# Will this change to a Trainium2 kernel pass its check?

The kernel runs 3 model parts in a row (switch, bloom560, glmedge) on the 8 cores of one Trainium2 chip. It is written with Tile and Bass and kept as a source tree under src/, which a build step joins into one file. The check builds it, runs it in the instruction-level simulator with the race detector on, and compares the outputs with a reference. The source before the change passes.

## The change

~~~diff
--- a/src/bloom/attend.py
+++ b/src/bloom/attend.py
@@ -2,7 +2,7 @@
 from src.common.exchange import Link
 from src.common.kinds import P
 from src.common.linear import evacuate
-ORDER = (1, 3, 2, 7, 6, 5, 4, 0)
+ORDER = (3, 2, 1, 7, 6, 5, 4, 0)
 def open_swap(env, b):
     b["mix_in"] = env.sb("bl_mix_in")
     b["swap"] = Link(env, [b["mix_in"][:]])
--- a/src/bloom/output.py
+++ b/src/bloom/output.py
@@ -4,8 +4,9 @@
 from src.common.order import rows_of
 PARTS = {"odd": (1, slice(0, HALF), slice(0, 1024))} | {n: (0, slice(HALF, P), cols) for n, cols in enumerate(COLS)}
 def clear(env, g):
-    g["y"] = env.sb("gl_y")
-    env.nc.gpsimd.memset(g["y"][:], 0.0)
+    g["y"], g["sum"] = [env.sb(f"gl_y{h}") for h in range(2)], []
+    for y in g["y"]:
+        env.nc.gpsimd.memset(y[:], 0.0)
 def home(env, b, name):
     parity, part, cols = PARTS[name]
     rows, of_rank = rows_of(b["y1_all"][:, :], parity)
@@ -17,18 +18,15 @@
     finish(env, b, False, COLS[0])
     b["link"].run(home(env, b, 0))
     store(env, b, "odd")
-def rest(env, b, marks):
-    sums(env, b, False, COLS[1])()
-    b["link"].run(swap(b, False, COLS[1]))
+def rest(env, b, beside, sends):
+    use = sums(env, b, False, COLS[1])
+    beside()
+    use()
+    b["link"].run(swap(b, False, COLS[1]), *sends())
     store(env, b, 0)
     finish(env, b, False, COLS[1])
     b["link"].run(home(env, b, 1))
-    for mark in marks:
-        mark()
-def last(env, b, g):
-    b["link"].run(b["link"].to_root(g["y"][:, :, :], [(lambda rank: g["y"][:, rank, :], g["sum"][:])]), b["link"].settle(
-        [b["pair"][:, 0].rearrange("p k t -> p (k t)"), b["theirs"][:], b["y1"][:], g["part"][:, :, :, :], g["sum"][:]]))
-    env.nc.sync.dma_start(out=env.outs[2][:, :].rearrange("t (r n) -> t r n", r=8), in_=g["y"][:, :, :])
-    store(env, b, 1)
-    b["link"].close()
+def settle(env, b, g):
+    return b["link"].settle([b["pair"][:, 0].rearrange("p k t -> p (k t)"), b["theirs"][:], b["y1"][:], g["part"][:, :, :, :],
+                             *(x[:] for x in g["sum"])])
 
--- a/src/bloom/plan.py
+++ b/src/bloom/plan.py
@@ -1,8 +1,8 @@
 from src.bloom.config import D, FH, KD, KF, KQ, SPAN
 from src.common.arena import Slot
 BL_SLOTS = [
-    Slot("bl_wq", (KQ, 128), "sw.proj", "bl.qkv"),
-    Slot("bl_wk", (KQ, 128), "sw.proj", "bl.qkv"),
+    Slot("bl_wq", (KQ, 128), "sw.proj", "bl.attn"),
+    Slot("bl_wk", (KQ, 128), "sw.proj", "bl.attn"),
     Slot("bl_wv", (KQ, 128), "sw.proj", "bl.attn"),
     Slot("bl_tail", (3, KQ, 128), "sw.norm", "bl.norm"),
     Slot("bl_ga", (2, KQ), "sw.norm", "bl.norm"),
--- a/src/bloom/project.py
+++ b/src/bloom/project.py
@@ -8,7 +8,7 @@
     b["pair"], b["from"], b["y1_all"] = env.sb("bl_pair"), env.sb("bl_from"), env.nc.dram_tensor("y1_all", [TOKENS, D], BF16)
     g["all"], g["parts"] = env.sb("gl_all"), env.sb("gl_parts")
     b["link"] = Link(env, [b["pair"][:, 1].rearrange("p k t -> p (k t)"), b["from"][:], g["all"][:], g["parts"][:, :, :, :],
-                           b["y1_all"][:, :], g["y"][:, :, :]], 13, tied=False, own=True)
+                           b["y1_all"][:, :], *(y[:, :, :] for y in g["y"])], 14, tied=False, own=True)
 def project_out(env, b):
     nc = env.nc
     x2, row = env.sb("bl_x2"), RowStats(env)
--- a/src/bloom/qkv.py
+++ b/src/bloom/qkv.py
@@ -26,8 +26,7 @@
 class Projections:
     def __init__(self, env, b):
         self.env, self.nc, self.b = env, env.nc, b
-        self.ps = {("k", 1): env.ps("wide", [P, 1024], F32)[:, 0:512], ("q", 1): env.ps("low", [P, 512], F32)[:]}
-        self.ps |= {(name, 0): env.ps("half", [P, 512], F32)[:] for name in "qk"}
+        self.ps = {(name, n): env.ps("low" if n else "half", [P, 512], F32)[:] for n in range(2) for name in "qk"}
         self.vs = [env.ps("mid", [P, 4, P], F32) for _ in range(2)]
     def rows(self, name, part, n):
         for k in range(*PARTS[part]):
@@ -55,18 +54,24 @@
         for n in range(2):
             for name in "qk":
                 p.rows(name, part, n)
-            p.values(part, n)
+        p.values(part, 0)
     p.rows("q", last, 0)
     p.rows("k", last, 0)
     p.copy_q(0, 0, "dve")
     p.copy_k(0)
     p.copy_q(0, 1, "dve")
-    p.rows("k", last, 1)
-    p.copy_k(1)
-    p.rows("q", last, 1)
-    def turn(n):
+    def values(n):
+        if n:
+            for part in range(last):
+                p.values(part, n)
         p.values(last, n)
         evacuate(env, b["v"][n][:], p.vs[n][:], "act")
-        p.copy_q(1, n, "act")
-    return [lambda: turn(0), lambda: turn(1)]
+    def keys():
+        p.rows("k", last, 1)
+        p.copy_k(1)
+    def queries():
+        p.rows("q", last, 1)
+        for head in range(2):
+            p.copy_q(1, head, "act")
+    return [lambda: values(0), lambda: (values(1), keys()), queries]
 
--- a/src/common/attention.py
+++ b/src/common/attention.py
@@ -30,7 +30,7 @@
             return
         unit = self.units[i][1]
         ps = self.s_ps[i] = self.env.ps("wide", [P, 1024], F32)
-        if unit.width < 640:
+        if unit.width < 640 and i > len(self.units) // 2:
             self.nc.tensor.matmul(ps[:, 0:256], lhsT=self.env.consts.ident[:], rhs=self.env.consts.warm[:, 0:256],
                                   start=True, stop=True)
         for n in range(0, unit.width, 512):
--- a/src/common/exchange.py
+++ b/src/common/exchange.py
@@ -1,7 +1,7 @@
 from concourse.bass import Dst, RemoteDMATransfer, Src
 from src.common.kinds import GROUPS
 from src.common.routes import ARMS, CROSSING, ENGINE_PAIRS, FAN_ENGINES, arms, engines_between, rank_of, reach
-RING = 15
+RING = 16
 class Link:
     def __init__(self, env, buffers, count=1, stream=None, tied=True, own=False):
         self.env = env
--- a/src/glm/down.py
+++ b/src/glm/down.py
@@ -1,22 +1,23 @@
 from src.common.kinds import F32, P
 from src.common.linear import evacuate
-from src.glm.config import KF, OUT
+from src.glm.config import HALF_D, KF, OUT
 from src.glm.hidden import flip
 def down(env, g, half_done):
-    nc = env.nc
-    g["part"], g["hid_t"] = env.sb("gl_part"), [env.sb(f"gl_hid_t{n}") for n in range(2)]
-    flip(env, g, 0)
-    for n in range(4):
-        h, cores = n // 2, slice(n % 2 * 4, n % 2 * 4 + 4)
-        ps = env.ps("low" if n % 2 else "mid", [P, 4, OUT // 2], F32)
-        for k in range(KF):
-            if n == 0 and k == KF // 2:
-                flip(env, g, 1)
+    g["part"] = env.sb("gl_part")
+    def products(ps, h, n, ks):
+        for k in ks:
             w = env.w["gl_down"][:, k, :] if k < 4 else env.w["gl_down_late"][:, k - 4, :]
-            nc.tensor.matmul(ps[:], lhsT=g["hid_t"][k // 3][:, k % 3, :],
-                             rhs=w.rearrange("p (s h c) -> p s h c", s=8, h=2)[:, cores, h, :], start=k == 0,
-                             stop=k == KF - 1)
-        evacuate(env, g["part"][:, h, cores, :], ps[:], "act" if n % 2 else "dve")
-        if n == 1:
-            half_done()
+            at = h * HALF_D + n * (HALF_D // 2)
+            env.nc.tensor.matmul(ps[:].rearrange("p s c -> p (s c)"), lhsT=g["hid_t"][k // 3][:, k % 3, :],
+                                 rhs=w[:, at:at + HALF_D // 2], start=k == 0, stop=k == KF - 1)
+    for h in range(2):
+        ps = [env.ps(bank, [P, 4, OUT // 2], F32) for bank in ("mid", "low")]
+        for ks in (range(3), range(3, KF)) if h == 0 else (range(KF),):
+            for n in range(2):
+                products(ps[n], h, n, ks)
+                if h == n == 0 and ks.start == 0:
+                    flip(env, g, 1)
+        for n, on in enumerate(("dve", "act")):
+            evacuate(env, g["part"][:, h, n * 4:n * 4 + 4, :], ps[n][:], on)
+        half_done(h)
 
--- a/src/glm/hidden.py
+++ b/src/glm/hidden.py
@@ -13,15 +13,18 @@
     for n in range(2):
         for name in ("gate", "up"):
             product(name, n, range(4))
-    hid = g["hid"] = env.sb("gl_hid")
+    hid, g["hid_t"] = env.sb("gl_hid"), [env.sb(f"gl_hid_t{n}") for n in range(2)]
+    g["hid"] = hid
     for n in range(2):
-        for name in ("gate", "up"):
-            product(name, n, range(4, 8))
+        product("gate", n, range(4, 8))
+        if n:
+            flip(env, g, 0)
+        product("up", n, range(4, 8))
         act, part = env.sb("gl_act"), slice(n * HALF, (n + 1) * HALF)
         nc.scalar.activation(out=act[:], in_=ps["gate", n][:], func=ACT.Silu, scale=g["scale"][:])
         nc.vector.scalar_tensor_tensor(out=hid[:, part], in0=ps["up", n][:], scalar=g["scale"][:], in1=act[:],
                                        op0=ALU.mult, op1=ALU.mult)
 def flip(env, g, n):
     flipped = transpose_blocks(env, "wide", g["hid"][:, n * HALF:(n + 1) * HALF], KF // 2)
-    evacuate(env, g["hid_t"][n][:], flipped[:], "dve" if n else "act")
+    evacuate(env, g["hid_t"][n][:], flipped[:], "dve")
 
--- a/src/glm/output.py
+++ b/src/glm/output.py
@@ -1,15 +1,18 @@
 import concourse.bass as bass
 from src.common.kinds import ALU, F32, P
 from src.common.linear import accumulate
-from src.glm.config import OUT
+from src.glm.config import HALF_D, OUT
 def spread(env, b, g, h):
     part = g["part"][:, h, :, :].rearrange("p s c -> p (s c)")
     return b["link"].broadcast(g["parts"][:, h, :, :], part, "rearrange", "R p (S n) -> S p R n")
-def total(env, g):
-    ps = env.ps("low", [P, 2, OUT // 2], F32)
-    for h in range(2):
-        accumulate(env, ps[:, h, :], ((env.consts.ident[:], g["parts"][:, h, r, :]) for r in range(8)))
-    g["sum"] = env.sb("gl_sum")
-    env.nc.vector.tensor_tensor(out=g["sum"][:], in0=ps[:].rearrange("p h c -> p (h c)"),
-                                in1=g["all"][:, bass.ds((env.pid & 3) * OUT, OUT)], op=ALU.add)
+def total(env, g, h):
+    ps, out = env.ps("mid" if h else "low", [P, OUT // 2], F32), env.sb(f"gl_sum{h}")
+    accumulate(env, ps[:], ((env.consts.ident[:], g["parts"][:, h, r, :]) for r in range(8)))
+    env.nc.vector.tensor_tensor(out=out[:], in0=ps[:], in1=g["all"][:, bass.ds(env.pid * (OUT // 2), OUT // 2)], op=ALU.add)
+    g["sum"].append(out)
+def home(env, b, g, h):
+    y = g["y"][h]
+    return b["link"].to_root(y[:, :, :], [(lambda rank: y[:, rank, :], g["sum"][h][:])])
+def store(env, g, h):
+    env.nc.sync.dma_start(out=env.outs[2][:, h * HALF_D:(h + 1) * HALF_D], in_=g["y"][h][:].rearrange("p r c -> p (r c)"))
 
--- a/src/glm/plan.py
+++ b/src/glm/plan.py
@@ -13,10 +13,10 @@
     *(Slot(f"gl_ht{half}", (4, 128), "gl.hidden", "gl.hidden") for half in range(2)),
     Slot("gl_act", (FC // 2,), "gl.hidden", "gl.hidden", "f32", bufs=2),
     Slot("gl_hid", (FC,), "gl.hidden", "gl.down"),
-    *(Slot(f"gl_hid_t{n}", (KF // 2, 128), "gl.down", "gl.down") for n in range(2)),
+    *(Slot(f"gl_hid_t{n}", (KF // 2, 128), "gl.hidden", "gl.down") for n in range(2)),
     Slot("gl_part", (2, 8, OUT // 2), "gl.down", "gl.out"),
     Slot("gl_parts", (2, 8, OUT // 2), "bl.proj", "gl.out"),
-    Slot("gl_sum", (OUT,), "gl.out", "gl.out"),
-    Slot("gl_y", (8, OUT), "bl.attn", "gl.out"),
+    *(Slot(f"gl_sum{h}", (OUT // 2,), "bl.last", "gl.out") for h in range(2)),
+    *(Slot(f"gl_y{h}", (8, OUT // 2), "bl.attn", "gl.out") for h in range(2)),
 ]
 
--- a/src/schedule.py
+++ b/src/schedule.py
@@ -134,11 +134,18 @@
     bl_output.even_half(env, b)
     env.enter("gl.down")
     marks = []
-    gl_down.down(env, g, lambda: marks.append(gl_output.spread(env, b, g, 0)))
-    marks.append(gl_output.spread(env, b, g, 1))
+    gl_down.down(env, g, lambda h: marks.append(gl_output.spread(env, b, g, h)))
     env.enter("bl.last")
-    bl_output.rest(env, b, marks)
+    def first_total():
+        marks[0]()
+        gl_output.total(env, g, 0)
+    bl_output.rest(env, b, first_total, lambda: [gl_output.home(env, b, g, 0)])
+    gl_output.store(env, g, 0)
     env.enter("gl.out")
-    gl_output.total(env, g)
-    bl_output.last(env, b, g)
+    marks[1]()
+    gl_output.total(env, g, 1)
+    b["link"].run(gl_output.home(env, b, g, 1), bl_output.settle(env, b, g))
+    gl_output.store(env, g, 1)
+    bl_output.store(env, b, 1)
+    b["link"].close()
 
~~~

## Review

The diff rewires the tail of src/schedule.py and makes the projections in src/bloom/qkv.py return three callables instead of two. Which lines of src/schedule.py enter the phases, consume the list from qkv and place the output calls?

~~~text
$ cat -n src/schedule.py | sed -n '74,151p'
74	    busiest.rounds()
75	    env.w.open("sw.proj", keep_warm(env, 5, "low"))
76	    spread(env, t["gm"], t["gm_row"], ("act", "act"))
77	    sw_route.load_most(env, t)
78	    sw_route.setup(env, t)
79	    keep_warm(env, 4)
80	    sw_project.project_out(env, t)
81	    sw_combine.first_tokens(env, t)
82	    sw_project.scale(env, t)
83	    bl_inputs.load_rows(env, b)
84	    env.vec.turn(LATE, late, "v_late")
85	    keep_warm(env, 10)
86	    sw_combine.more_rounds(env, t)
87	    keep_warm(env, 4)
88	    here = env.arrived(t["in"])
89	    env.w.open("experts", here)
90	    bl_inputs.load_folded(env, b, here)
91	    bl_inputs.load_wo(env, b)
92	    env.w.open("experts, late", here)
93	    sw_combine.first_round(env, t, lambda: bl_inputs.alibi(env, b))
94	    env.enter("sw.combine")
95	    bl_qkv.open_share(env, t, b)
96	    bl_inputs.fold_bias(env, b)
97	    env.w.open("gather", keep_warm(env, 2, "wide"))
98	    sw_combine.output(env, t, bl_norm.watch_first(env, t))
99	def bloom(env):
100	    t, b = env.t, env.b
101	    env.enter("bl.norm")
102	    bl_norm.first_norm(env, t, b)
103	    bl_qkv.share(env, b)
104	    bl_inputs.spread_rows(env, b)
105	    bl_inputs.fold_weights(env, b)
106	    bl_qkv.clear_queries(env, b)
107	    bl_qkv.also(env, b, lambda link: sw_combine.home(env, t, link))
108	    keep_warm(env, 14)
109	    env.enter("bl.qkv")
110	    rest_of_v = bl_qkv.project(env, b)
111	    bl_norm.residual(env, t, b)
112	    env.enter("bl.attn")
113	    bl_attend.open_swap(env, b)
114	    bl_output.clear(env, env.g)
115	    bl_attend.attend(env, b, rest_of_v)
116	    bl_attend.swap(env, b)
117	    env.enter("bl.proj")
118	    bl_project.open_link(env, b, env.g)
119	    env.w.open("bl.proj", keep_warm(env, 8))
120	    bl_project.project_out(env, b)
121	    env.enter("bl.hot")
122	    bl_mlp.odd_tokens(env, b)
123	    env.enter("bl.cold")
124	    b["use"] = bl_mlp.even_tokens(env, b)
125	def glm(env):
126	    b, g = env.b, env.g
127	    env.enter("gl.hidden")
128	    gl_prep.turn(env, g)
129	    b["use"]()
130	    b["link"].run(bl_mlp.swap(b, False, bl_mlp.COLS[0]), bl_output.home(env, b, "odd"))
131	    sw_combine.store(env, env.t)
132	    gl_prep.scales(env, g)
133	    gl_hidden.hidden(env, g)
134	    bl_output.even_half(env, b)
135	    env.enter("gl.down")
136	    marks = []
137	    gl_down.down(env, g, lambda: marks.append(gl_output.spread(env, b, g, 0)))
138	    marks.append(gl_output.spread(env, b, g, 1))
139	    env.enter("bl.last")
140	    bl_output.rest(env, b, marks)
141	    env.enter("gl.out")
142	    gl_output.total(env, g)
143	    bl_output.last(env, b, g)
~~~

Line 110 takes the list from bl_qkv.project, lines 112-115 enter bl.attn and hand it to bl_attend.attend; lines 125-143 show the old tail with rest and last. How does src/bloom/attend.py use ORDER, which the diff reorders, and the list rest_of_v?

~~~text
$ cat -n src/bloom/attend.py | sed -n '1,60p'
1	from src.common.attention import Group, Pipeline, Step, Unit
2	from src.common.exchange import Link
3	from src.common.kinds import P
4	from src.common.linear import evacuate
5	ORDER = (1, 3, 2, 7, 6, 5, 4, 0)
6	def open_swap(env, b):
7	    b["mix_in"] = env.sb("bl_mix_in")
8	    b["swap"] = Link(env, [b["mix_in"][:]])
9	def attend(env, b, extra):
10	    nc = env.nc
11	    mix_t = b["mix_t"] = env.sb("bl_mix_t")
12	    groups = (ORDER[0:4], ORDER[4:7], ORDER[7:8])
13	    def group_of(i):
14	        return next(n for n, tiles in enumerate(groups) if i in tiles)
15	    def flip(i):
16	        place = sorted(groups[group_of(i)]).index(i)
17	        def end(bank, mix, first, last):
18	            nc.tensor.matmul(bank[:, place, :], lhsT=mix[:], rhs=env.consts.placed[:], start=first, stop=last,
19	                             skip_group_check=True)
20	        return end
21	    def finish(n, first, last, on):
22	        at = sorted(groups[n]).index(first)
23	        return lambda bank: evacuate(env, mix_t[:, first:last + 1, :], bank[:, at:at + last - first + 1, :], on,
24	                                     bias=b["b_v"][:])
25	    def unit(i, head):
26	        part, first, width = slice(head * 64, head * 64 + 64), 896 - i * P, (i + 1) * P
27	        return Unit(b["q"][head][i // 4][:, i % 4 * P:(i % 4 + 1) * P], lambda n, w: b["k"][n][:, 0:w],
28	                    lambda j: b["v"][j // 4][:, j % 4, part], b["bias"][:, head, first:first + width], width, head,
29	                    "dve" if i in ORDER[6:] else "turns")
30	    made = [Group(4, {"a": finish(0, 1, 3, "dve"), "b": finish(0, 7, 7, "act")}), Group(3, {"a": finish(1, 4, 6, "act")}),
31	            Group(1, {"a": finish(2, 0, 0, "dve")})]
32	    steps = [Step([unit(i, 0), unit(i, 1)], flip(i), made[group_of(i)], "wide" if i in ORDER[6:] else "low") for i in ORDER]
33	    Pipeline(env, "bl", steps).run(extra, 14, [
34	        ("scores", 15), ("softmax", 14), ("softmax", 15), ("values", 11), ("flip", 13), ("copy", 12, "dve"), ("scale", 11),
35	        ("values", 12), ("invert", 13), ("copy", 13, "dve"), ("flip", 14), ("flip", 15), ("values", 13), ("end", 11),
36	        ("copy", 14, "dve"), ("copy", 15, "dve"), ("invert", 15), ("values", 14), ("values", 15), ("scale", 13), ("end", 13),
37	        ("finish", 13), ("scale", 15), ("end", 15), ("finish", 15)])
38	def swap(env, b):
39	    b["swap"].broadcast(b["mix_in"][:], b["mix_t"][:], "rearrange", "R p S t -> S p R t")()
40	    b["swap"].close()
~~~

ORDER fills groups and steps (lines 12, 32); line 33 passes the list as extra to Pipeline.run, and line 27 reads b["k"][n], line 28 b["v"][j // 4]. In src/common/attention.py, the file the diff also changes, which banks do scores, flip and values take?

~~~text
$ cat -n src/common/attention.py | sed -n '1,80p'
1	from dataclasses import dataclass
2	from typing import Any, Callable
3	from src.common.kinds import ACT, ALU, BF16, F32, P, bcast
4	HEAD = 64
5	@dataclass
6	class Unit:
7	    q: Any
8	    k: Callable
9	    v: Callable
10	    bias: Any
11	    width: int
12	    place: int = 0
13	    copy: str = "turns"
14	class Group:
15	    def __init__(self, size, finish: dict, bank="low"):
16	        self.size, self.finish, self.bank, self.ps, self.count = size, finish, bank, None, 0
17	class Step:
18	    def __init__(self, units, flip: Callable, group: Group, bank="low"):
19	        self.units, self.flip, self.group, self.bank = units, flip, group, bank
20	        self.out = self.total = self.inv = None
21	class Pipeline:
22	    def __init__(self, env, layer, steps):
23	        self.env, self.nc, self.layer, self.steps = env, env.nc, layer, steps
24	        self.units = [(step, unit) for step in steps for unit in step.units]
25	        self.s_ps, self.p, self.t_ps, self.pt = {}, {}, {}, {}
26	    def sb(self, name):
27	        return self.env.sb(f"{self.layer}_at_{name}")
28	    def scores(self, i):
29	        if i == len(self.units):
30	            return
31	        unit = self.units[i][1]
32	        ps = self.s_ps[i] = self.env.ps("wide", [P, 1024], F32)
33	        if unit.width < 640:
34	            self.nc.tensor.matmul(ps[:, 0:256], lhsT=self.env.consts.ident[:], rhs=self.env.consts.warm[:, 0:256],
35	                                  start=True, stop=True)
36	        for n in range(0, unit.width, 512):
37	            w = min(512, unit.width - n)
38	            mm = self.nc.tensor.matmul(ps[:, n:n + w], lhsT=unit.q, rhs=unit.k(n // 512, w), start=True, stop=True)
39	            if i == n == 0:
40	                self.env.w.open(f"{self.layer}.attn", mm)
41	    def softmax(self, i):
42	        step, unit = self.units[i]
43	        w, s, top = unit.width, self.sb("s"), self.sb("top")
44	        self.nc.vector.tensor_tensor_reduce(out=s[:, :w], in0=self.s_ps.pop(i)[:, :w], in1=unit.bias, scale=-1.0,
45	                                            scalar=3.0e38, op0=ALU.add, op1=ALU.min, accum_out=top[:])
46	        if step.total is None:
47	            step.total = self.sb("sum")
48	        p = self.p[i] = self.sb("p")
49	        self.nc.scalar.activation(out=p[:, :w], in_=s[:, :w], func=ACT.Exp, bias=top[:], scale=-1.0,
50	                                  accum_out=step.total[:, unit.place:unit.place + 1])
51	    def tiles(self, i):
52	        unit = self.units[i][1]
53	        tiles = unit.width // P
54	        return tiles, tiles if tiles < 4 or unit.copy == "dve" else (tiles + 1) // 2
55	    def flip(self, i):
56	        p, apart, (tiles, cut) = self.p.pop(i), self.units[i][1].copy == "apart", self.tiles(i)
57	        for on in ("act", "dve"):
58	            if on == "act" or apart:
59	                ps = self.env.ps("mid", [P, 8, P], BF16)
60	            self.t_ps[i, on] = ps
61	        for j in (*range(cut, tiles), *range(cut)) if apart else range(tiles):
62	            self.nc.tensor.transpose(self.t_ps[i, "dve" if j < cut else "act"][:, j, :], p[:, j * P:(j + 1) * P],
63	                                     self.env.consts.ident[:])
64	    def copy(self, i, on):
65	        (tiles, cut), ps = self.tiles(i), self.t_ps[i, on]
66	        if on == "dve":
67	            pt = self.pt[i, on] = self.sb("ptd" if cut <= 4 else "pt")
68	            self.nc.vector.tensor_copy(out=pt[:, :cut, :], in_=ps[:, :cut, :])
69	        elif cut < tiles:
70	            pt = self.pt[i, on] = self.sb("pta")
71	            self.nc.scalar.copy(out=pt[:, :tiles - cut, :], in_=ps[:, cut:tiles, :])
72	    def values(self, i):
73	        step, unit = self.units[i]
74	        if step.out is None:
75	            step.out = self.env.ps(step.bank, [P, len(step.units), HEAD], F32)
76	        tiles, cut = self.tiles(i)
77	        for j in range(tiles):
78	            pt = self.pt[i, "dve"][:, j, :] if j < cut else self.pt[i, "act"][:, j - cut, :]
79	            self.nc.tensor.matmul(step.out[:, unit.place, :], lhsT=pt, rhs=unit.v(j), start=j == 0, stop=j == tiles - 1)
80	    def last_of_step(self, i):
~~~

The same lines left open which banks and tiles the three new callables of the diff write. In src/bloom/qkv.py, how are the psum tiles, the weights bl_wq and bl_wk, and copy_q and copy_k laid out in the source before the change?

~~~text
$ cat -n src/bloom/qkv.py | sed -n '1,75p'
1	from src.bloom.config import KQ, NEW, TOKENS
2	from src.common.exchange import Link
3	from src.common.kinds import BF16, F32, P
4	from src.common.linear import evacuate
5	PARTS = ((0, 3), (3, 6))
6	def open_share(env, t, b):
7	    b["hall"] = [env.sb(f"bl_hall{part}") for part in range(len(PARTS))]
8	    t["y0_all"] = env.nc.dram_tensor("y0_all", [TOKENS, NEW], BF16)
9	    b["share"] = Link(env, [*(tile[:].rearrange("p r k t -> p r (k t)") for tile in b["hall"]), t["y0_all"][:, :],
10	                            b["wo"][1][:, :, :].rearrange("p c d -> p (c d)")], len(PARTS) + 2, stream="bloom")
11	def share(env, b):
12	    for mark in [b["share"].broadcast(tile[:].rearrange("p r k t -> p r (k t)"),
13	                                      b["ht"][:, first:last, :].rearrange("p k t -> p (k t)"), "repeat", "R p x -> S p R x")
14	                 for tile, (first, last) in zip(b["hall"], PARTS)]:
15	        mark()
16	def also(env, b, home):
17	    mine, theirs = (wo[:, :, :].rearrange("p c d -> p (c d)") for wo in b["wo"])
18	    b["share"].run(home(b["share"]), b["share"].to_peer(theirs, mine))
19	    b["share"].close()
20	    env.w.open("bl.qkv", env.note())
21	def clear_queries(env, b):
22	    b["q"] = [[env.sb(f"bl_q{head}{n}") for n in range(2)] for head in range(2)]
23	    for n in range(2):
24	        for head in range(2):
25	            env.nc.gpsimd.memset(b["q"][head][n][64 - head * 64:128 - head * 64, :], 0.0)
26	class Projections:
27	    def __init__(self, env, b):
28	        self.env, self.nc, self.b = env, env.nc, b
29	        self.ps = {("k", 1): env.ps("wide", [P, 1024], F32)[:, 0:512], ("q", 1): env.ps("low", [P, 512], F32)[:]}
30	        self.ps |= {(name, 0): env.ps("half", [P, 512], F32)[:] for name in "qk"}
31	        self.vs = [env.ps("mid", [P, 4, P], F32) for _ in range(2)]
32	    def rows(self, name, part, n):
33	        for k in range(*PARTS[part]):
34	            mm = self.nc.tensor.matmul(
35	                self.ps[name, n].rearrange("p (r t) -> p r t", r=4), lhsT=self.b["w" + name][:, k, :],
36	                rhs=self.b["hall"][part][:, n * 4:(n + 1) * 4, k - PARTS[part][0], :], start=k == 0, stop=k == KQ - 1)
37	        return mm
38	    def values(self, part, n):
39	        for i in range(4):
40	            for k in range(*PARTS[part]):
41	                self.nc.tensor.matmul(
42	                    self.vs[n][:, i, :], lhsT=self.b["hall"][part][:, 4 * n + i, k - PARTS[part][0], :],
43	                    rhs=self.b["wv"][:, k, :], start=k == i == 0, stop=k == KQ - 1 and i == 3, skip_group_check=True)
44	    def copy_q(self, n, head, on):
45	        mine = slice(head * 64, head * 64 + 64)
46	        evacuate(self.env, self.b["q"][head][n][mine, :], self.ps["q", n][mine, :], on, scale=0.125,
47	                 bias=self.b["b_q"][mine, :])
48	    def copy_k(self, n):
49	        evacuate(self.env, self.b["k"][n][:], self.ps["k", n], "act", bias=self.b["b_k"][:])
50	def project(env, b):
51	    for name in "kv":
52	        b[name] = [env.sb(f"bl_{name}{n}") for n in range(2)]
53	    p, last = Projections(env, b), len(PARTS) - 1
54	    for part in range(last):
55	        for n in range(2):
56	            for name in "qk":
57	                p.rows(name, part, n)
58	            p.values(part, n)
59	    p.rows("q", last, 0)
60	    p.rows("k", last, 0)
61	    p.copy_q(0, 0, "dve")
62	    p.copy_k(0)
63	    p.copy_q(0, 1, "dve")
64	    p.rows("k", last, 1)
65	    p.copy_k(1)
66	    p.rows("q", last, 1)
67	    def turn(n):
68	        p.values(last, n)
69	        evacuate(env, b["v"][n][:], p.vs[n][:], "act")
70	        p.copy_q(1, n, "act")
71	    return [lambda: turn(0), lambda: turn(1)]
~~~

Up to line 80 the printed lines do not show where extra is called; they show scores taking wide (line 32), flip taking mid (59), values taking step.bank (75). qkv.py holds mid for vs (31), and the diff puts q and k of half 1 into low. Which index calls each entry of extra?

~~~text
$ cat -n src/common/attention.py | sed -n '80,150p'
80	    def last_of_step(self, i):
81	        return 0 <= i < len(self.units) and self.units[i][0].units[-1] is self.units[i][1]
82	    def invert(self, i):
83	        if self.last_of_step(i):
84	            step, n = self.units[i][0], len(self.units[i][0].units)
85	            step.inv = self.sb("inv")
86	            self.nc.vector.reciprocal(out=step.inv[:, :n], in_=step.total[:, :n])
87	    def scale(self, i):
88	        if self.last_of_step(i):
89	            step, n = self.units[i][0], len(self.units[i][0].units)
90	            step.mix = self.sb("mix")
91	            self.nc.vector.tensor_tensor(out=step.mix[:, :n * HEAD].rearrange("p (n c) -> p n c", n=n), in0=step.out[:],
92	                                         in1=bcast(step.inv[:, :n], HEAD), op=ALU.mult)
93	    def end(self, i):
94	        if self.last_of_step(i):
95	            step, group = self.units[i][0], self.units[i][0].group
96	            if group.ps is None:
97	                group.ps = self.env.ps(group.bank, [P, group.size, P], F32)
98	            group.count += 1
99	            step.flip(group.ps, step.mix, group.count == 1, group.count == group.size)
100	            return group if group.count == group.size else None
101	    def finish(self, i, *names):
102	        group = self.units[i][0].group
103	        for name in names or group.finish:
104	            group.finish[name](group.ps)
105	    def run(self, extra, turns, tail):
106	        self.scores(0)
107	        for i in range(turns):
108	            self.scores(i + 1)
109	            self.softmax(i)
110	            if i < len(extra):
111	                extra[i]()
112	            self.invert(i - 2)
113	            if i >= 3:
114	                self.values(i - 3)
115	            if i >= 1:
116	                self.flip(i - 1)
117	            self.scale(i - 3)
118	            if i >= 1:
119	                self.copy(i - 1, "act")
120	            if i >= 2:
121	                self.copy(i - 2, "dve")
122	            if self.end(i - 4) and i + 1 < turns:
123	                self.finish(i - 4)
124	        for what, *args in tail:
125	            getattr(self, what)(*args)
~~~

The callables of the diff reach the reads of bl_hall (lines 36 and 42) and of bl_wq or bl_wk (line 35); the diff makes part 0 of the hall read inside the attention phase. What lifetimes and bufs are declared for hall, weights and the psum banks mid, low, half and wide, and where?

~~~text
$ grep -rnE 'bl_hall|bl_w[qkv]"|bl_mix|bl_[qkv]\{|bl_at_|bl_pair|gl_all|bl_from|"(half|mid|low|wide)": |Slot\(f?"gl_|Bank|PSUM|bufs=|^from src.*plan|sw_hid' src
src/bloom/project.py:8:    b["pair"], b["from"], b["y1_all"] = env.sb("bl_pair"), env.sb("bl_from"), env.nc.dram_tensor("y1_all", [TOKENS, D], BF16)
src/bloom/project.py:9:    g["all"], g["parts"] = env.sb("gl_all"), env.sb("gl_parts")
src/bloom/plan.py:4:    Slot("bl_wq", (KQ, 128), "sw.proj", "bl.qkv"),
src/bloom/plan.py:5:    Slot("bl_wk", (KQ, 128), "sw.proj", "bl.qkv"),
src/bloom/plan.py:6:    Slot("bl_wv", (KQ, 128), "sw.proj", "bl.attn"),
src/bloom/plan.py:14:    Slot("bl_fold", (KQ, 128), "bl.norm", "bl.norm", "f32", bufs=2),
src/bloom/plan.py:32:    *(Slot(f"bl_hall{part}", (8, KQ // 2, 128), "sw.proj", "bl.attn") for part in range(2)),
src/bloom/plan.py:33:    *(Slot(f"bl_q{head}{n}", (512,), "bl.norm", "bl.attn") for head in range(2) for n in range(2)),
src/bloom/plan.py:34:    *(Slot(f"bl_k{n}", (512,), "bl.qkv", "bl.attn") for n in range(2)),
src/bloom/plan.py:35:    *(Slot(f"bl_v{n}", (4, 128), "bl.qkv", "bl.attn") for n in range(2)),
src/bloom/plan.py:36:    Slot("bl_mix_t", (8, 128), "bl.attn", "bl.proj"),
src/bloom/plan.py:37:    Slot("bl_mix_in", (8, 128), "bl.attn", "bl.proj"),
src/bloom/plan.py:39:    Slot("bl_pair", (2, KD, 128), "bl.proj", "bl.cold"),
src/bloom/plan.py:42:    Slot("bl_from", (D,), "bl.proj", "gl.out"),
src/bloom/attend.py:7:    b["mix_in"] = env.sb("bl_mix_in")
src/bloom/attend.py:11:    mix_t = b["mix_t"] = env.sb("bl_mix_t")
src/bloom/qkv.py:7:    b["hall"] = [env.sb(f"bl_hall{part}") for part in range(len(PARTS))]
src/bloom/qkv.py:22:    b["q"] = [[env.sb(f"bl_q{head}{n}") for n in range(2)] for head in range(2)]
src/switch/experts.py:51:    t["hid"], t["back"] = env.sb("sw_hid"), [env.sb(f"sw_back{j}") for j in range(STACK)]
src/switch/plan.py:5:    Slot("sw_x", (D,), "sw.norm", "sw.norm", bufs=4),
src/switch/plan.py:6:    Slot("sw_sq", (D,), "sw.norm", "sw.norm", bufs=2),
src/switch/plan.py:7:    Slot("sw_ss", (2,), "sw.norm", "sw.norm", "f32", bufs=2),
src/switch/plan.py:8:    Slot("sw_xs", (D,), "sw.norm", "sw.norm", bufs=4),
src/switch/plan.py:10:    Slot("sw_raw_w", (KD, 192), "sw.norm", "sw.qkv", bufs=3),
src/switch/plan.py:28:    Slot("sw_sq2", (D // 2,), "sw.proj", "sw.proj", bufs=2),
src/switch/plan.py:51:    Slot("sw_hid", (KF, SLOT_COLS), "sw.proj", "sw.combine"),
src/switch/plan.py:52:    Slot("sw_act", (SLOT_COLS,), "sw.proj", "sw.combine", "f32", bufs=4),
src/schedule.py:8:from src.bloom.plan import BL_SLOTS
src/schedule.py:11:from src.common.plan import COMMON_SLOTS, attention_slots
src/schedule.py:18:from src.glm.plan import GL_SLOTS
src/schedule.py:26:from src.switch.plan import SW_SLOTS
src/common/arena.py:7:BANKS = {"wide": (0, 2, 2), "half": (2, 1, 2), "mid": (4, 1, 2), "low": (6, 1, 2), "lows": (6, 2, 1)}
src/common/arena.py:43:        self.pool = env.stack.enter_context(env.tc.tile_pool(name="arena", bufs=1))
src/common/arena.py:44:        self.banks = env.stack.enter_context(env.tc.psum_pool(name="banks", bufs=1))
src/common/arena.py:56:            [s.parts, *s.shape], self.types[s.dtype], name=f"{name}_{self.count}", tag=name, bufs=s.bufs,
src/common/arena.py:63:            shape, dtype, name=f"{name}_{self.count}", tag=name, bufs=bufs, offset=first * BANK_BYTES,
src/common/plan.py:9:    Slot("c_note", (1,), "sw.norm", "gl.out", bufs=2),
src/common/plan.py:23:        Slot(f"{layer}_at_s", (1024,), stage, stage, "f32", bufs=3),
src/common/plan.py:24:        Slot(f"{layer}_at_p", (1024,), stage, stage, bufs=3),
src/common/plan.py:25:        *(Slot(f"{layer}_at_pt{on}", (4, 128), stage, stage, bufs=3) for on in "ad"),
(62 lines in all)
~~~

Lines 108-111 call extra[i] after scores(i + 1), before values(i - 3) and flip(i - 1); arena.py line 7 puts half on banks 2-3, under the second wide buffer. The hazards are bl_wq and bl_wk memory, the wide bank in glm flip, Link ring counts and stale waits. How does src/common/arena.py place slots?

~~~text
$ cat -n src/common/arena.py | sed -n '1,78p'
1	from dataclasses import dataclass
2	from math import prod
3	from concourse import mybir
4	from src.common.kinds import BF16, F32, P
5	SBUF_BYTES = 212_863 // 32 * 32
6	SIZE = {"bf16": 2, "f32": 4, "i32": 4}
7	BANKS = {"wide": (0, 2, 2), "half": (2, 1, 2), "mid": (4, 1, 2), "low": (6, 1, 2), "lows": (6, 2, 1)}
8	BANK_BYTES = 2048
9	@dataclass
10	class Slot:
11	    name: str
12	    shape: tuple
13	    first: str
14	    last: str
15	    dtype: str = "bf16"
16	    bufs: int = 1
17	    parts: int = P
18	    @property
19	    def bytes(self):
20	        return -(-prod(self.shape) * SIZE[self.dtype] // 32) * 32
21	def place(slots, order):
22	    at = {stage: i for i, stage in enumerate(order)}
23	    spans = {s.name: (at[s.first], at[s.last]) for s in slots}
24	    assert len(spans) == len(slots), "two slots have one name"
25	    placed, offsets = [], {}
26	    for s in sorted(slots, key=lambda s: (spans[s.name][0] - spans[s.name][1], -s.bytes * s.bufs)):
27	        a, b = spans[s.name]
28	        taken = sorted((o, o + n) for o, n, c, d in placed if c <= b and a <= d)
29	        off = 0
30	        for lo, hi in taken:
31	            if off + s.bytes * s.bufs <= lo:
32	                break
33	            off = max(off, hi)
34	        assert off + s.bytes * s.bufs <= SBUF_BYTES, f"{s.name}: {off} + {s.bytes * s.bufs} bytes do not fit"
35	        placed.append((off, s.bytes * s.bufs, a, b))
36	        offsets[s.name] = off
37	    return offsets
38	class Arena:
39	    def __init__(self, env, slots, order):
40	        self.slots = {s.name: s for s in slots}
41	        self.offsets = place(slots, order)
42	        self.types = {"bf16": BF16, "f32": F32, "i32": mybir.dt.int32}
43	        self.pool = env.stack.enter_context(env.tc.tile_pool(name="arena", bufs=1))
44	        self.banks = env.stack.enter_context(env.tc.psum_pool(name="banks", bufs=1))
45	        self.order, self.now, self.count = list(order), 0, 0
46	    def enter(self, stage):
47	        self.now += 1
48	        assert self.order[self.now - 1] == stage, f"stage {stage} is out of order"
49	    def sbuf(self, name):
50	        s = self.slots[name]
51	        now = self.order[self.now - 1]
52	        live = self.order[self.order.index(s.first):self.order.index(s.last) + 1]
53	        assert now in live, f"{name} lives in {live}, not in {now}"
54	        self.count += 1
55	        return self.pool.tile(
56	            [s.parts, *s.shape], self.types[s.dtype], name=f"{name}_{self.count}", tag=name, bufs=s.bufs,
57	            offset=self.offsets[name])
58	    def psum(self, name, shape, dtype):
59	        first, banks, bufs = BANKS[name]
60	        self.count += 1
61	        assert prod(shape[1:]) * (4 if dtype == F32 else 2) <= banks * BANK_BYTES
62	        return self.banks.tile(
63	            shape, dtype, name=f"{name}_{self.count}", tag=name, bufs=bufs, offset=first * BANK_BYTES,
64	            padded_shape=[P, banks * BANK_BYTES // (4 if dtype == F32 else 2)] if len(shape) == 2 else None)
~~~

arena.py lines 26-36 place slots by inclusive stage spans and assert the fit; lines 58-64 give psum offsets with half inside wide, but those lines do not show how overlapping tags are ordered. The diff moves flip(0) into the middle of src/glm/hidden.py. Which banks hold gate and up there when flip takes wide?

~~~text
$ cat -n src/glm/hidden.py | sed -n '1,30p'
1	from src.common.kinds import ACT, ALU, F32, P
2	from src.common.linear import evacuate
3	from src.common.transpose import transpose_blocks
4	from src.glm.config import FC, KF, KH
5	HALF = FC // 2
6	def hidden(env, g):
7	    nc = env.nc
8	    ps = {(name, n): env.ps("low" if n else "mid", [P, HALF], F32) for n in range(2) for name in ("gate", "up")}
9	    def product(name, n, ks):
10	        for k in ks:
11	            nc.tensor.matmul(ps[name, n][:], lhsT=g["ht"][k // 4][:, k % 4, :],
12	                             rhs=env.w["gl_" + name][:, k, n * HALF:(n + 1) * HALF], start=k == 0, stop=k == KH - 1)
13	    for n in range(2):
14	        for name in ("gate", "up"):
15	            product(name, n, range(4))
16	    hid = g["hid"] = env.sb("gl_hid")
17	    for n in range(2):
18	        for name in ("gate", "up"):
19	            product(name, n, range(4, 8))
20	        act, part = env.sb("gl_act"), slice(n * HALF, (n + 1) * HALF)
21	        nc.scalar.activation(out=act[:], in_=ps["gate", n][:], func=ACT.Silu, scale=g["scale"][:])
22	        nc.vector.scalar_tensor_tensor(out=hid[:, part], in0=ps["up", n][:], scalar=g["scale"][:], in1=act[:],
23	                                       op0=ALU.mult, op1=ALU.mult)
24	def flip(env, g, n):
25	    flipped = transpose_blocks(env, "wide", g["hid"][:, n * HALF:(n + 1) * HALF], KF // 2)
26	    evacuate(env, g["hid_t"][n][:], flipped[:], "dve" if n else "act")
~~~

Line 8 of hidden.py answers: gate and up hold mid and low, so flip in wide meets neither. Two points from the diff stay open: copy_k(1), which reads b["b_k"], now runs in bl.attn, and total(0) takes low between sums and use in src/bloom/output.py. Which banks does sums hold?

~~~text
$ grep -rnE 'sums|env\.ps\(|b_k"|b_\{|b_q"|"b_|Slot\(f?"bl_(b|f|c|w|r)|yield|return|"(mid|low|half|wide)"|settle|\.run\(' src/bloom
src/bloom/norm.py:23:            return row.take(t["y0"][:, part])
src/bloom/norm.py:28:    return then
src/bloom/norm.py:34:    keep_warm(env, 12, "wide")
src/bloom/norm.py:35:    flipped = [turn_blocks(env, bank, xh[:, k:NEW], KQ // 2, KQ, env.consts.natural) for bank, k in (("mid", 0), ("low", KQ // 2))]
src/bloom/norm.py:46:    for half, bank in ((0, "mid"), (1, "low")):
src/bloom/output.py:1:from src.bloom.mlp import COLS, HALF, finish, sums, swap
src/bloom/output.py:12:    return b["link"].to_root(rows[:, cols], [(lambda rank: of_rank(rank)[:, cols], b["y1"][part, cols])])
src/bloom/output.py:18:    b["link"].run(home(env, b, 0))
src/bloom/output.py:21:    sums(env, b, False, COLS[1])()
src/bloom/output.py:22:    b["link"].run(swap(b, False, COLS[1]))
src/bloom/output.py:25:    b["link"].run(home(env, b, 1))
src/bloom/output.py:29:    b["link"].run(b["link"].to_root(g["y"][:, :, :], [(lambda rank: g["y"][:, rank, :], g["sum"][:])]), b["link"].settle(
src/bloom/inputs.py:18:    return [(first, rows(src, 0, [[run, P], [1, run]])),
src/bloom/inputs.py:38:    env.w.group([b["rows"]], [(b["rows"][0:1, i, :], rows(env.ins[f"bloom560_b_{name}"], 0, [[D, 1], [1, D]]))
src/bloom/inputs.py:46:    ps = env.ps("low", [P, 4], F32)
src/bloom/inputs.py:51:        bias = b["b_" + name] = env.sb("bl_b" + name)
src/bloom/inputs.py:53:    nc.vector.tensor_scalar(out=b["b_q"][:], in0=b["b_q"][:], scalar1=0.125, scalar2=None, op0=ALU.mult)
src/bloom/mlp.py:11:    bank = env.ps("low" if b["turn"] % 2 else "mid", [P, 2, HALF], F32)
src/bloom/mlp.py:16:    return lambda k: b["pair"][:, who, k, :].rearrange("p (a t) -> p a t", t=HALF)
src/bloom/mlp.py:19:    return lambda k: b["pair"][:, :, k, part]
src/bloom/mlp.py:22:    return (slice(0, HALF), slice(HALF, P))[::1 if odd else -1]
src/bloom/mlp.py:23:def sums(env, b, odd, part):
src/bloom/mlp.py:25:    bank = env.ps("wide", [P, 1024], F32)[:, 0:part.stop - part.start]
src/bloom/mlp.py:31:    return use
src/bloom/mlp.py:34:    return b["link"].to_peer(b["from"][own, part], b["theirs"][theirs, part])
src/bloom/mlp.py:37:    return env.nc.vector.tensor_tensor(out=b["y1"][own, part], in0=b["x2"][own, part], in1=b["from"][own, part], op=ALU.add)
src/bloom/mlp.py:56:        use = sums(env, b, True, COLS[n])
src/bloom/mlp.py:63:            b["link"].run(swap(b, True, COLS[0]))
src/bloom/mlp.py:64:    b["link"].run(swap(b, True, COLS[1]), odd_half(env, b, 0))
src/bloom/mlp.py:68:    return b["link"].to_all(env.g["all"][:, part], b["y1"][0:HALF, part], [0, 1])
src/bloom/mlp.py:78:    b["link"].run(odd_half(env, b, 1))
src/bloom/mlp.py:80:    return sums(env, b, False, COLS[0])
src/bloom/project.py:25:    keep_warm(env, 10, "wide")
src/bloom/project.py:27:    keep_warm(env, 4, "wide")
src/bloom/project.py:30:    b["link"].run(b["link"].to_peer(theirs, mine))
src/bloom/plan.py:4:    Slot("bl_wq", (KQ, 128), "sw.proj", "bl.qkv"),
src/bloom/plan.py:5:    Slot("bl_wk", (KQ, 128), "sw.proj", "bl.qkv"),
src/bloom/plan.py:6:    Slot("bl_wv", (KQ, 128), "sw.proj", "bl.attn"),
src/bloom/plan.py:9:    Slot("bl_ba", (2, KQ), "sw.norm", "sw.combine"),
src/bloom/plan.py:10:    Slot("bl_wo0", (4, D), "sw.proj", "bl.proj"),
(66 lines in all)
~~~

mlp.py line 25 answers that sums holds wide, so total(0) in low takes another bank; those lines name bl_b tiles without their last stage, so that lifetime stays open. The printed runs and broadcasts on b["link"] list 13 transfers before the change, 14 after. In src/common/exchange.py, how does Link use count, RING and semaphores?

~~~text
$ cat -n src/common/exchange.py | sed -n '1,80p'
1	from concourse.bass import Dst, RemoteDMATransfer, Src
2	from src.common.kinds import GROUPS
3	from src.common.routes import ARMS, CROSSING, ENGINE_PAIRS, FAN_ENGINES, arms, engines_between, rank_of, reach
4	RING = 15
5	class Link:
6	    def __init__(self, env, buffers, count=1, stream=None, tied=True, own=False):
7	        self.env = env
8	        self.guard = env.tc.collective(replica_groups=GROUPS, shared_outs=buffers, sems=count + own, stream=stream,
9	                                       alternate_barrier_sems=not tied)
10	        self.cc = self.guard.__enter__()
11	        self.sems = list(self.cc.sems)
12	        self.own, self.sent = self.sems.pop() if own else None, [0] * ARMS
13	    def close(self):
14	        self.guard.__exit__(None, None, None)
15	    def take(self, count=1):
16	        taken, self.sems = self.sems[:count], self.sems[count:]
17	        assert len(taken) == count, "open the link with more semaphores"
18	        return taken
19	    def broadcast(self, dst, src, kind, pattern):
20	        (sem,) = self.take()
21	        count = self.cc.remote_dma_broadcast_einops(dst, src, remote_sem=sem, local_sem=self.own, **{kind: pattern})
22	        if self.own:
23	            self.sent = [n + self.env.nc.gpsimd.remote_dma_broadcast_local_sem_inc for n in self.sent]
24	        return lambda: self.cc.wait_inc(sem, count, acquire=[dst])
25	    def run(self, *steps):
26	        for arm in arms(self.env):
27	            for send, _ in steps:
28	                send(arm)
29	        for _, mark in steps:
30	            mark()
31	    def send(self, arm, dst, src, sem, rank):
32	        core, mask = reach(arm, rank)
33	        self.cc.remote_dma(dst, src, remote_sem=sem, pid=core.pnc, routing_id=core.rid, dma_engine_mask=mask,
34	                           local_sem=self.own)
35	        self.sent[arm.logical] += mask.bit_count()
36	    def to_peer(self, dst, src, whole=None):
37	        (sem,) = self.take()
38	        def send(arm):
39	            to, of = (x(rank_of(arm)) if callable(x) else x for x in (dst, src))
40	            self.send(arm, to, of, sem, rank_of(arm) ^ 1)
41	        return send, lambda: self.cc.wait_inc(sem, 16, acquire=[dst if whole is None else whole])
42	    def to_all(self, dst, src, senders):
43	        (sem,) = self.take()
44	        rows = src.shape[0]
45	        def send(arm):
46	            if rank_of(arm) in senders:
47	                first = senders.index(rank_of(arm)) * rows
48	                self.cc.remote_dma_fused(fan_out(arm, sem, dst[first:first + rows], src), local_sem=self.own)
49	                self.sent[arm.logical] += 16
50	        return send, lambda: self.cc.wait_inc(sem, len(senders) * FAN_ENGINES, acquire=[dst])
51	    def to_root(self, every, pieces):
52	        (sem,) = self.take()
53	        def send(arm):
54	            for slot, mine in pieces:
55	                self.send(arm, slot(rank_of(arm)), mine, sem, 0)
56	            if not rank_of(arm):
57	                self.cc.wait_inc(sem, len(pieces) * sum(engines_between(r, 0) for r in range(8)), acquire=[every])
58	        return send, lambda: None
59	    def settle(self, sources):
60	        def wait(arm):
61	            self.cc.wait_inc(self.own, self.sent[arm.logical], acquire_for_writing=sources, block_collective=True)
62	            self.sent[arm.logical] = 0
63	        return wait, lambda: None
64	def root_stores(env, stores):
65	    for arm in arms(env):
66	        if not rank_of(arm):
67	            for out, src in stores:
68	                env.nc.gpsimd.dma_start(out=out, in_=src)
69	def fan_out(arm, recv, slot, src):
70	    near, far = ([pair for pair in ENGINE_PAIRS if bool(pair & CROSSING) == crosses] for crosses in (False, True))
71	    sends = []
72	    for to in range(8):
73	        core, _ = reach(arm, to)
74	        mask = (near if to // 4 == rank_of(arm) // 4 else far).pop()
75	        sends.append(RemoteDMATransfer(srcs=[Src(src)], dma_engine_mask=mask,
76	                                       dsts=[Dst(slot, rid=core.rid, pnc=core.pnc, write_sem=recv.sem)]))
77	    return sends
~~~

Lines 11-63 of exchange.py answer: each transfer takes one semaphore, the last is own, and only rank 0 calls wait_inc in to_root, after its own sends of that transfer. RING is not used in those lines. Where is RING used, which other Links draw on it, and which slots end in or start at bl.attn, the biases included?

~~~text
$ grep -rnE 'RING\b|Link\(env|"bl_b|\{[a-z]+\}".*for .* in .*"qkv"|collective|"bl\.attn"|attention_slots' src
src/main.py:6:    spec = {f"switch_w_{n}": (None, PAIR) for n in "qkv"}
src/main.py:9:    spec |= {f"bloom560_w_{n}": (None, ALL) for n in "qkv"} | {f"bloom560_b_{n}": (ALL,) for n in "qkv"}
src/bloom/inputs.py:13:    for key, slot in (("tail", "bl_tail"), ("ga", "bl_ga"), ("ba", "bl_ba")):
src/bloom/inputs.py:51:        bias = b["b_" + name] = env.sb("bl_b" + name)
src/bloom/inputs.py:70:    b["bias"] = env.sb("bl_bias")
src/bloom/project.py:10:    b["link"] = Link(env, [b["pair"][:, 1].rearrange("p k t -> p (k t)"), b["from"][:], g["all"][:], g["parts"][:, :, :, :],
src/bloom/plan.py:6:    Slot("bl_wv", (KQ, 128), "sw.proj", "bl.attn"),
src/bloom/plan.py:9:    Slot("bl_ba", (2, KQ), "sw.norm", "sw.combine"),
src/bloom/plan.py:16:    Slot("bl_bq", (1,), "sw.combine", "bl.attn", "f32"),
src/bloom/plan.py:17:    Slot("bl_bk", (1,), "sw.combine", "bl.attn", "f32"),
src/bloom/plan.py:18:    Slot("bl_bv", (1,), "sw.combine", "bl.attn", "f32"),
src/bloom/plan.py:19:    Slot("bl_slope_raw", (2,), "sw.qkv", "bl.attn"),
src/bloom/plan.py:20:    Slot("bl_slope", (2,), "sw.proj", "bl.attn", "f32"),
src/bloom/plan.py:22:    Slot("bl_bias", (2, SPAN), "sw.proj", "bl.attn", "f32"),
src/bloom/plan.py:24:    Slot("bl_bo", (D,), "bl.norm", "bl.proj"),
src/bloom/plan.py:25:    Slot("bl_bdown", (D,), "bl.norm", "bl.proj"),
src/bloom/plan.py:32:    *(Slot(f"bl_hall{part}", (8, KQ // 2, 128), "sw.proj", "bl.attn") for part in range(2)),
src/bloom/plan.py:33:    *(Slot(f"bl_q{head}{n}", (512,), "bl.norm", "bl.attn") for head in range(2) for n in range(2)),
src/bloom/plan.py:34:    *(Slot(f"bl_k{n}", (512,), "bl.qkv", "bl.attn") for n in range(2)),
src/bloom/plan.py:35:    *(Slot(f"bl_v{n}", (4, 128), "bl.qkv", "bl.attn") for n in range(2)),
src/bloom/plan.py:36:    Slot("bl_mix_t", (8, 128), "bl.attn", "bl.proj"),
src/bloom/plan.py:37:    Slot("bl_mix_in", (8, 128), "bl.attn", "bl.proj"),
src/bloom/attend.py:8:    b["swap"] = Link(env, [b["mix_in"][:]])
src/bloom/qkv.py:9:    b["share"] = Link(env, [*(tile[:].rearrange("p r k t -> p r (k t)") for tile in b["hall"]), t["y0_all"][:, :],
src/switch/experts.py:16:    link = Link(env, [into[:]])
src/switch/experts.py:19:RING = ["mid", "low", "mid", "low"]
src/switch/experts.py:30:            return nc.scalar.activation(out=acts[i % len(RING)][:], in_=bank[:, 0:COLS], func=ACT.Relu)
src/switch/experts.py:33:                    for x in (acts[i % len(RING)][:], bank[:, COLS:2 * COLS]))
src/switch/experts.py:52:    acts = [env.sb("sw_act") for _ in RING]
src/switch/experts.py:54:        run_plain(env, RING, hidden_jobs(env, t, inp, acts) + result_jobs(env, t, None))
src/switch/experts.py:57:        pipe = Pipe(env, "experts", RING, tiles)
src/switch/experts.py:59:    link = Link(env, [home[:] for home in homes], STACK)
src/switch/plan.py:56:    Slot("sw_y0", (D,), "sw.combine", "bl.attn"),
src/switch/attend.py:3:from src.common.exchange import RING, Link
src/switch/attend.py:8:    t["swap"] = Link(env, [t["mix_in"][:], *(tile[:, :, :, :] for tile in t["ht"])], RING)
src/schedule.py:11:from src.common.plan import COMMON_SLOTS, attention_slots
src/schedule.py:27:ORDER = ["sw.norm", "sw.qkv", "sw.attn", "sw.proj", "sw.combine", "bl.norm", "bl.qkv", "bl.attn", "bl.proj", "bl.hot",
src/schedule.py:30:    slots = COMMON_SLOTS + SW_SLOTS + BL_SLOTS + GL_SLOTS + attention_slots("sw") + attention_slots("bl")
src/schedule.py:112:    env.enter("bl.attn")
src/common/stream.py:5:RING = 4
(48 lines in all)
~~~

The answer: plan.py lines 16-18 keep the biases through bl.attn, lines 32-35 hall, q, k and v; src/switch/attend.py line 8 opens a Link with RING semaphores. Open, from arena.py line 34, is whether the longer bl_wq and bl_wk fit beside other slots spanning bl.attn. Is HALF_D, imported by the diff, defined, and what is env.pid?

~~~text
$ grep -rnE 'Slot\(.*"(sw\.[a-z]+|bl\.(norm|qkv|attn))", "(gl\.[a-z]+|bl\.(proj|hot|cold|last))"|, stage, stage|^(D|KQ|KD|KF|FH|SPAN|OUT|HALF_D|D, |.*HALF_D).* = |\.pid = |def rank_of' src
src/bloom/config.py:2:D = 1024
src/bloom/config.py:3:KD = D // 128
src/bloom/config.py:5:KQ = NEW // 128
src/bloom/config.py:8:FH = F // 2
src/bloom/config.py:9:KF = FH // 128
src/bloom/config.py:11:SPAN = 1024
src/bloom/plan.py:10:    Slot("bl_wo0", (4, D), "sw.proj", "bl.proj"),
src/bloom/plan.py:11:    Slot("bl_wo1", (4, D), "sw.proj", "bl.proj"),
src/bloom/plan.py:12:    Slot("bl_up", (KD, FH), "sw.proj", "bl.cold"),
src/bloom/plan.py:13:    Slot("bl_down", (KF, D), "bl.norm", "bl.last"),
src/bloom/plan.py:24:    Slot("bl_bo", (D,), "bl.norm", "bl.proj"),
src/bloom/plan.py:25:    Slot("bl_bdown", (D,), "bl.norm", "bl.proj"),
src/bloom/plan.py:26:    Slot("bl_x", (D,), "bl.qkv", "bl.proj", "f32"),
src/bloom/plan.py:27:    Slot("bl_stats", (4, 6), "sw.combine", "bl.proj", "f32"),
src/bloom/plan.py:28:    Slot("bl_agg", (2,), "sw.combine", "bl.proj", "f32"),
src/bloom/plan.py:29:    Slot("bl_rstd", (1,), "sw.combine", "bl.proj", "f32"),
src/bloom/plan.py:30:    Slot("bl_xh", (D,), "bl.norm", "bl.proj"),
src/bloom/plan.py:36:    Slot("bl_mix_t", (8, 128), "bl.attn", "bl.proj"),
src/bloom/plan.py:37:    Slot("bl_mix_in", (8, 128), "bl.attn", "bl.proj"),
src/switch/config.py:3:D = 768
src/switch/config.py:4:KD = D // 128
src/switch/config.py:7:KF = F // 128
src/common/routes.py:10:def rank_of(arm):
src/common/plan.py:4:    Slot("c_ident", (128,), "sw.norm", "gl.out"),
src/common/plan.py:9:    Slot("c_note", (1,), "sw.norm", "gl.out", bufs=2),
src/common/plan.py:10:    Slot("c_warm", (512,), "sw.norm", "gl.out"),
src/common/plan.py:15:    Slot("c_eps0", (1,), "sw.norm", "gl.hidden", "f32"),
src/common/plan.py:16:    Slot("c_eps1", (1,), "sw.norm", "bl.proj", "f32"),
src/common/plan.py:18:    Slot("v_late", (count(LATE),), "sw.proj", "bl.cold", "f32"),
src/common/plan.py:23:        Slot(f"{layer}_at_s", (1024,), stage, stage, "f32", bufs=3),
src/common/plan.py:24:        Slot(f"{layer}_at_p", (1024,), stage, stage, bufs=3),
src/common/plan.py:25:        *(Slot(f"{layer}_at_pt{on}", (4, 128), stage, stage, bufs=3) for on in "ad"),
src/common/plan.py:26:        Slot(f"{layer}_at_pt", (8, 128), stage, stage, bufs=2),
src/common/plan.py:27:        Slot(f"{layer}_at_top", (1,), stage, stage, "f32", bufs=4),
src/common/plan.py:28:        Slot(f"{layer}_at_sum", (2,), stage, stage, "f32", bufs=4),
src/common/plan.py:29:        Slot(f"{layer}_at_inv", (2,), stage, stage, "f32", bufs=4),
src/common/plan.py:30:        Slot(f"{layer}_at_mix", (128,), stage, stage, bufs=2),
src/common/env.py:17:        self.pid = self.nc.partition_id(engines=[mybir.EngineType.Pool, mybir.EngineType.DVE, mybir.EngineType.SP,
src/glm/config.py:1:D = 2048
src/glm/config.py:2:HALF_D = 1024
(45 lines in all)
~~~

HALF_D answers at src/glm/config.py line 2; env.py line 17 sets pid from partition_id, though its map to rank was not read. The lines leave the fit of bl_wq and bl_wk open, because sizes such as FH and the GLM weight slots were not printed. Does the check pass, or does the longer span of the two slots or another open point fail?

## Verdict

1. The change moves the late half-1 k and q products and the early half-1 v products into bl.attn, extends the slots bl_wq and bl_wk to that stage, and splits the GLM sums and stores by half.
2. Stale reads: bl_wq and bl_wk now end at bl.attn; hall, bl_bq and bl_bk already do (src/bloom/plan.py 16-17, 32).
3. Order: run calls extra[i] at step i (attention.py 108-111). The tile order 3, 2, 1 gives units 0-5, which read half 0 of q, k and v; tile 7 is unit 6, scored at i = 5, after queries at i = 2.
4. Banks: flip(0) asks for mid at i = 1, after vs[0] is evacuated; values(0) asks for low at i = 3, after k and q are copied. GLM flip takes wide while gate and up hold mid and low (hidden.py 8); sums holds wide, total(0) low.
5. Semaphores: 13 printed transfers plus one to_root make 14, and own is separate (exchange.py 8-18). Rank 0 calls `wait_inc` after its sends (51-58), and settle covers both sums; no cycle shows.
6. Columns: half h, rank r, c is h*HALF_D + r*128 + c in down and store; total adds column pid*128 + c of gl_all to the sum of either half.
7. Open: the fit of the two longer slots (arena.py 34), how RING semaphores are reused, and the map from pid to rank. The fit weighs most; it likely holds.

Forecast: passes.

## The check

~~~text
tile_stack_switch_bloom560_glmedge.py: 43 modules, 1867 lines
Relative error of output 0 in the simulator: 3.935e-03
Relative error of output 1 in the simulator: 6.663e-03
Relative error of output 2 in the simulator: 7.668e-03
1 passed
~~~

## What the pass rests on

The check passed, so the fit, the semaphores and the pid map, open before, did not fail there. In ORDER, tile 7, which reads k[1] and q half 1 (attend.py lines 27-29), comes after queries at step 2. Does the library refuse a read of a tile not yet written at the build, or leave it to the run?

~~~text
$ grep -rnE '[Uu]ninitialized|potentially conflicting|before (it is |being )?written|never written|not been written|without (a )?writ|read before|unwritten' lib/concourse
(library or docs, not printed)
~~~

The grep pointed to lib/concourse/bass_interp_rust.pyi lines 453-462, where reading unwritten or foreign bytes raises in the simulator by default; no build refusal of such a read appeared among its lines. With tile 7 moved from units 6 and 7 to units 2 and 3, does scores(2) read k[1] ahead of its copy?

ORDER keeps tiles 3, 2 and 1, which read half 0, ahead of tile 7, the first reader of k[1] and of half 1 of q. Pipeline.run calls scores(i + 1) before extra[i]; keys is in extra[1] and queries is extra[2]. With tile 7 second, scores(2) is called at i = 1 before keys, so its matmul is traced before copy_k(1) and the half 1 copies of q. The memset of clear_queries has written the other rows of half 1 of q, but nothing earlier in the trace has written k[1] or the rows of q that the copies fill, so the simulator should report a bad read there. The groups keep their members.

~~~diff
--- a/src/bloom/attend.py
+++ b/src/bloom/attend.py
@@ -2,7 +2,7 @@
 from src.common.exchange import Link
 from src.common.kinds import P
 from src.common.linear import evacuate
-ORDER = (3, 2, 1, 7, 6, 5, 4, 0)
+ORDER = (3, 7, 2, 1, 6, 5, 4, 0)
 def open_swap(env, b):
     b["mix_in"] = env.sb("bl_mix_in")
     b["swap"] = Link(env, [b["mix_in"][:]])
~~~

Bad read: the build likely succeeds, then the simulator should stop at the score matmul of tile 7 in src/common/attention.py line 38, reading unwritten or foreign bytes in bl_q01 or bl_k0's partner bl_k1.

~~~text
tile_stack_switch_bloom560_glmedge.py: 43 modules, 1867 lines
E   concourse.bass_interp.WorkerFailure: Worker process crashed during simulation: 2 (exit code 1), 3 (exit code 1), 4 (exit code 1), 5 (exit code 1), 7 (exit code 1), 8 (exit code 1)
E   Worker 2 raised RuntimeError: Attempt to read data for sbuf tensor bl_q01_380_2897 (id: 241) accessed memory that's potentially conflicting with
E     - sw_down_200_1408 (debug: Some(OpDebugInfo(OpDebugInfoData { op_name: None, tensorizer_id: None, filename: Some("tile_stack_switch_bloom560_glmedge.py"), lineno: Some(87), bass_funcname: Some("common_arena__Arena.sbuf"), kernel_name: Some("test_tile_stack_switch_bloom560_glmedge:timed_kernel"), 
E    [len(self.mem_ids) = 398]
E   caused by RuntimeError: in instruction I-7552: OpDebugInfo(OpDebugInfoData { op_name: None, tensorizer_id: None, filename: Some("tile_stack_switch_bloom560_glmedge.py"), lineno: Some(542), bass_funcname: Some("common_attention__Pipeline.scores"), kernel_name: Some("test_tile_stack_switch_bloom560_glmedge:timed_kernel"), 
E   (The other workers' errors are in this exception's `raised`, and on stderr.)
1 failed
~~~

## Why

In the changed src/bloom/qkv.py, the copies into bl_k1 and into half 1 of q stand in the second and third callables, which Pipeline.run in src/common/attention.py calls at i = 1 and i = 2. The changed ORDER in src/bloom/attend.py puts tile 7, the first reader of those halves, at units 6 and 7, so scores(6) is called at i = 5. With tile 7 second, scores(2) is called at i = 1 before both, and worker 2 stopped in Pipeline.scores, where a read of bl_q01 met bytes of sw_down. That run bears out the order for bl_q01; it does not isolate bl_k1, the longer weight slots, the banks or the Link counts. In these runs the kernel held with tile 7 scored after the half 1 copies of q, and failed with it scored before them.

Read before the verdict: src/schedule.py:74-151, src/bloom/attend.py:1-60, src/common/attention.py:1-80, src/bloom/qkv.py:1-75, src/common/attention.py:80-150, src/common/arena.py:1-78, src/glm/hidden.py:1-30, src/common/exchange.py:1-80.
